# Will this change to a Trainium2 kernel pass its check?

The kernel runs 3 model parts in a row (wan, longf, mobilellm) on the 8 cores of one Trainium2 chip. It is written with Tile and Bass and kept as a source tree under src/, which a build step joins into one file. The check builds it, runs it in the instruction-level simulator with the race detector on, and compares the outputs with a reference. The source before the change passes.

## The change

~~~diff
--- a/src/common/attend.py
+++ b/src/common/attend.py
@@ -5,7 +5,7 @@
         self.q, self.keys, self.values, self.out, self.store, self.scale, self.masks = q, keys, values, out, store, scale, masks
         self.width = sum(k.shape[1] for k in keys)
 class Attend:
-    def __init__(self, kit, s, units, wide, out_bank, heat=(), refill=0):
+    def __init__(self, kit, s, units, wide, out_bank, heat=(), refill=(0, None)):
         self.refill = refill
         self.kit, self.s, self.units, self.wide, self.out_bank, self.heat = kit, s, units, wide, out_bank, heat
         self.scored, self.topped, self.exped, self.ready, self.turned, self.emptied, self.mixed = ({} for _ in range(7))
@@ -103,8 +103,8 @@
             for m in ([n] if self.wide else [0, 1] if n == 0 else [n + 1]):
                 if m <= last:
                     self.scores(m)
-            if n == self.refill:
-                self.s.refill(self.s.pe, self.scored[n])
+            if n == self.refill[0]:
+                self.s.refill(self.s.pe, self.scored[n], self.refill[1])
             if n < len(self.heat):
                 warm(self.kit, self.s, *self.heat[n])
             if 0 <= n - 1 <= last:
--- a/src/common/stream.py
+++ b/src/common/stream.py
@@ -1,11 +1,11 @@
 from src.common.arena import RING_SLOTS, SLOT_BYTES
 class Load:
-    def __init__(self, name, shape, parts):
+    def __init__(self, name, shape, parts, whole=False):
         size = 2
         for d in shape:
             size *= d
         assert size <= SLOT_BYTES, (name, size)
-        self.name, self.shape, self.parts = name, shape, parts
+        self.name, self.shape, self.parts, self.whole = name, shape, parts, whole
 PIECE = 512
 WHOLE = 1537
 def pieces(dst, src):
@@ -16,8 +16,8 @@
     size = n // parts
     at = (slice(None),) * (len(dst.shape) - 1)
     return [(dst[(*at, slice(i * size, (i + 1) * size))], src[(*at, slice(i * size, (i + 1) * size))]) for i in range(parts)]
-def block(name, src, shape):
-    return Load(name, shape, lambda view: [(view, src)])
+def block(name, src, shape, whole=False):
+    return Load(name, shape, lambda view: [(view, src)], whole)
 class Stream:
     def __init__(self, kit, loads):
         self.nc, self.slots, self.loads = kit.nc, kit.sb.ring, loads
@@ -35,7 +35,8 @@
         return flat.rearrange(f"p ({dims}) -> p {dims}", **{f"d{j}": d for j, d in enumerate(load.shape)})
     def issue(self, count=0):
         i = self.issued
-        for dst, src in (piece for pair in self.loads[i].parts(self.view(i)) for piece in pieces(*pair)):
+        load = self.loads[i]
+        for dst, src in (piece for pair in load.parts(self.view(i)) for piece in ([pair] if load.whole else pieces(*pair))):
             self.nc.sync.dma_start(out=dst, in_=src).then_inc(self.sems[i % RING_SLOTS], 16)
             count += 16
         self.issued += 1
--- a/src/wan/attention.py
+++ b/src/wan/attention.py
@@ -4,7 +4,7 @@
 from src.common.warm import warm
 from src.wan import config as C
 HEAT = ((6, 4), (7, 4), (6, 3))
-REFILL = 4
+REFILL = (4, "w_co0")
 def unit(kit, s, n):
     sb, (h, i) = kit.sb, divmod(n, C.TILES)
     o = kit.bank(6 + n % 2)[:, 0:128]
--- a/src/wan/weights.py
+++ b/src/wan/weights.py
@@ -14,13 +14,13 @@
     w_o = ins["wan_w_o"][:, :].rearrange("(g h p) c -> p g h c", h=3, p=128)
     out += [block(f"w_o{i}", w_o[:, i % 2 * 2:i % 2 * 2 + 2, i // 2, :], (2, D)) for i in range(6)]
     for name in ("cq", "co"):
-        out += [block(f"w_{name}{i}", rows(ins[f"wan_w_{name}"], 2 * i, 2), (2, D)) for i in range(6)]
+        out += [block(f"w_{name}{i}", rows(ins[f"wan_w_{name}"], 2 * i, 2), (2, D), True) for i in range(6)]
     for b, (c, n) in enumerate(UP_BLOCKS):
         out += [block(f"w_up{b}_{i}", rows(ins["wan_w_up"], 6 * i, 6)[:, :, c:c + n], (6, n)) for i in range(2)]
     w = ins["wan_w_down"]
     for half in range(2):
         cols = slice(half * HALF, (half + 1) * HALF)
-        out += [block(f"w_down{half}_{i}", rows(w, 4 * i, 4)[:, :, cols], (4, HALF)) for i in range(4)]
+        out += [block(f"w_down{half}_{i}", rows(w, 4 * i, 4)[:, :, cols], (4, HALF), True) for i in range(4)]
         last = lambda view, cols=cols: [(view[:, 0, :], w[2048:2176, cols]), (view[64:128, 1, :], w[2176:2240, cols])]
         out.append(Load(f"w_down{half}_4", (2, HALF), last))
     assert all(isinstance(x, Load) for x in out)
~~~

## Review

The diff changes Stream.issue in src/common/stream.py so that loads flagged whole send one DMA, and passes a name to refill. What do the rest of Stream, its semaphores, its waits and its refill method do with the count of issued pieces and with a third argument?

~~~text
$ cat -n src/common/stream.py | sed -n '1,80p'
1	from src.common.arena import RING_SLOTS, SLOT_BYTES
2	class Load:
3	    def __init__(self, name, shape, parts):
4	        size = 2
5	        for d in shape:
6	            size *= d
7	        assert size <= SLOT_BYTES, (name, size)
8	        self.name, self.shape, self.parts = name, shape, parts
9	PIECE = 512
10	WHOLE = 1537
11	def pieces(dst, src):
12	    n = dst.shape[-1]
13	    parts = -(-n // PIECE)
14	    if parts == 1 or n % parts or n >= WHOLE:
15	        return [(dst, src)]
16	    size = n // parts
17	    at = (slice(None),) * (len(dst.shape) - 1)
18	    return [(dst[(*at, slice(i * size, (i + 1) * size))], src[(*at, slice(i * size, (i + 1) * size))]) for i in range(parts)]
19	def block(name, src, shape):
20	    return Load(name, shape, lambda view: [(view, src)])
21	class Stream:
22	    def __init__(self, kit, loads):
23	        self.nc, self.slots, self.loads = kit.nc, kit.sb.ring, loads
24	        self.at = {load.name: i for i, load in enumerate(loads)}
25	        assert len(self.at) == len(loads)
26	        self.issued, self.released = 0, 0
27	        self.sems = [kit.tc.alloc_semaphore(f"slot{i}") for i in range(RING_SLOTS)]
28	    def view(self, i):
29	        load = self.loads[i]
30	        n = 1
31	        for d in load.shape:
32	            n *= d
33	        flat = self.slots[i % RING_SLOTS][:, 0:n]
34	        dims = " ".join(f"d{j}" for j in range(len(load.shape)))
35	        return flat.rearrange(f"p ({dims}) -> p {dims}", **{f"d{j}": d for j, d in enumerate(load.shape)})
36	    def issue(self, count=0):
37	        i = self.issued
38	        for dst, src in (piece for pair in self.loads[i].parts(self.view(i)) for piece in pieces(*pair)):
39	            self.nc.sync.dma_start(out=dst, in_=src).then_inc(self.sems[i % RING_SLOTS], 16)
40	            count += 16
41	        self.issued += 1
42	        return count
43	    def slot(self, name):
44	        return self.at[name] % RING_SLOTS
45	    def free(self, upto):
46	        ready = self.issued < min(self.at[upto] if upto else len(self.loads), self.released + RING_SLOTS)
47	        return self.issued % RING_SLOTS if ready else None
48	    def release(self, name):
49	        assert self.at[name] == self.released, (name, self.loads[self.released].name)
50	        self.released += 1
51	    def get(self, name):
52	        i = self.at[name]
53	        assert self.released <= i < self.issued, (name, i, self.released, self.issued)
54	        return self.view(i)
~~~

Stream.free at lines 45-47 of src/common/stream.py takes an upto name, bounds issue by its index, and Stream has no refill method; issue returns its count argument plus 16 for each DMA it starts. Following the name refill from the diff: where is refill defined, who calls it, with which arguments, and which of them reach free or issue?

~~~text
$ grep -rnE 'refill|REFILL|\.free\(|\.issue\(|\.release\(|RING_SLOTS|SLOT_BYTES' src
src/wan/norm.py:78:        s.refill(dve, ready, "w_o5")
src/wan/output.py:12:        s.refill(pe, ends[0])
src/wan/up.py:36:                s.refill(pe, n)
src/wan/attention.py:7:REFILL = 4
src/wan/attention.py:27:            pipe = Attend(kit, s, [unit(kit, s, n) for n in range(C.HEADS * C.TILES)], True, lambda n: 6 + n % 2, HEAT, REFILL)
src/wan/ffn.py:38:                s.refill(pe, n)
src/common/arena.py:3:RING_SLOTS, SLOT_BYTES = 17, 6144
src/common/arena.py:43:            nc.alloc_sbuf_tensor_at(f"ring{i}", [128, SLOT_BYTES // 2], BF, offset=base + i * SLOT_BYTES)
src/common/arena.py:44:            for i in range(RING_SLOTS)
src/common/arena.py:46:        at, self.of, named = RING_SLOTS * SLOT_BYTES, {}, {r[0]: r for r in rows}
src/common/lines.py:36:        stream.release(name)
src/common/lines.py:38:            self.refill()
src/common/lines.py:39:    def refill(self, line=None, n=None, upto=None):
src/common/lines.py:43:        while (slot := stream.free(upto)) is not None:
src/common/lines.py:46:            self.loaded[slot] = stream.issue(self.loaded.get(slot, 0))
src/common/lines.py:50:            slot = stream.free(None)
src/common/lines.py:51:            self.loaded[slot] = stream.issue()
src/common/stream.py:1:from src.common.arena import RING_SLOTS, SLOT_BYTES
src/common/stream.py:7:        assert size <= SLOT_BYTES, (name, size)
src/common/stream.py:27:        self.sems = [kit.tc.alloc_semaphore(f"slot{i}") for i in range(RING_SLOTS)]
src/common/stream.py:33:        flat = self.slots[i % RING_SLOTS][:, 0:n]
src/common/stream.py:39:            self.nc.sync.dma_start(out=dst, in_=src).then_inc(self.sems[i % RING_SLOTS], 16)
src/common/stream.py:44:        return self.at[name] % RING_SLOTS
src/common/stream.py:46:        ready = self.issued < min(self.at[upto] if upto else len(self.loads), self.released + RING_SLOTS)
src/common/stream.py:47:        return self.issued % RING_SLOTS if ready else None
src/common/attend.py:8:    def __init__(self, kit, s, units, wide, out_bank, heat=(), refill=0):
src/common/attend.py:9:        self.refill = refill
src/common/attend.py:106:            if n == self.refill:
src/common/attend.py:107:                self.s.refill(self.s.pe, self.scored[n])
src/longf/project.py:22:                    s.refill(pe)
src/longf/attention.py:22:                    s.refill(pe)
~~~

The definition is refill(line, n, upto) at line 39 of src/common/lines.py; it loops over stream.free(upto) and calls issue at line 46. Callers are in wan, longf and attend.py, and line 38 of lines.py itself, where a drop without hold calls it. Following those lines: what waits does refill place before a DMA overwrites a slot, and what value do readers of a slot wait for?

~~~text
$ cat -n src/common/lines.py | sed -n '1,75p'
1	from contextlib import contextmanager
2	class Line:
3	    def __init__(self, engine, sem):
4	        self.engine, self.sem, self.n = engine, sem, 0
5	    def did(self, inst, by=1):
6	        inst.then_inc(self.sem, by)
7	        self.n += by
8	        return self.n
9	    def after(self, line, n=None):
10	        self.engine.wait_ge(line.sem, line.n if n is None else n)
11	class Section:
12	    def __init__(self, kit):
13	        nc, sem = kit.nc, kit.sems
14	        self.kit, self.done, self.loaded, self.read, self.groups = kit, {}, {}, {}, {}
15	        self.pe, self.dve, self.act = Line(nc.tensor, sem["pe"]), Line(nc.vector, sem["dve"]), Line(nc.scalar, sem["act"])
16	        self.pool, self.sp = Line(nc.gpsimd, sem["pool"]), Line(nc.sync, sem["sp"])
17	    def finish(self, line, *tensors, n=None):
18	        self.done.setdefault((line.sem, line.n if n is None else n), []).extend(t[:] for t in tensors)
19	    def load(self, group, tensor, parts, engine=None):
20	        engine = engine or self.kit.nc.sync
21	        sem = self.kit.sems[group]
22	        entry = self.groups.setdefault(group, [sem, 0, []])
23	        for dst, src in parts:
24	            engine.dma_start(out=dst, in_=src).then_inc(sem, 16)
25	            entry[1] += 16
26	        entry[2].append(tensor)
27	    def weights(self, name, line=None):
28	        stream = self.kit.stream
29	        slot = stream.slot(name)
30	        if slot in self.loaded:
31	            (line or self.pe).engine.wait_ge(stream.sems[slot], self.loaded[slot])
32	        return stream.get(name)
33	    def drop(self, name, line=None, n=None, hold=False):
34	        stream, line = self.kit.stream, line or self.pe
35	        self.read[stream.slot(name)] = (line, line.n if n is None else n)
36	        stream.release(name)
37	        if not hold:
38	            self.refill()
39	    def refill(self, line=None, n=None, upto=None):
40	        stream = self.kit.stream
41	        if line:
42	            self.sp.after(line, n)
43	        while (slot := stream.free(upto)) is not None:
44	            if slot in self.read:
45	                self.sp.after(*self.read[slot])
46	            self.loaded[slot] = stream.issue(self.loaded.get(slot, 0))
47	    def prefetch(self, count):
48	        stream = self.kit.stream
49	        for _ in range(count):
50	            slot = stream.free(None)
51	            self.loaded[slot] = stream.issue()
52	    def keep(self, *names):
53	        stream = self.kit.stream
54	        for name in names:
55	            self.read[stream.slot(name)] = (self.pe, self.pe.n)
56	    def close(self):
57	        stream = self.kit.stream
58	        for slot, (line, n) in self.read.items():
59	            if slot not in self.loaded:
60	                self.finish(line, stream.slots[slot], n=n)
61	        for line in (self.pe, self.dve, self.act, self.pool, self.sp):
62	            if line.n:
63	                self.done.setdefault((line.sem, line.n), [])
64	        for sem, n, tensors in self.groups.values():
65	            self.done.setdefault((sem, n), []).extend(t[:] for t in tensors)
66	        for slot, n in self.loaded.items():
67	            self.done.setdefault((stream.sems[slot], n), []).append(stream.slots[slot][:])
68	@contextmanager
69	def section(kit, name):
70	    s = Section(kit)
71	    with kit.tc.tile_critical(name=name, done=s.done):
72	        yield s
73	        s.close()
~~~

Section.refill waits for line and for self.read[slot] when the slot has an entry; read and loaded are per Section, and weights waits the accumulated loaded count returned by issue. Hazard candidates: an unissued load at get, a lost read wait, queue blocking. From the grep hit output.py:12: what does the wan output code refill, drop and wait for?

~~~text
$ cat -n src/wan/output.py | sed -n '1,60p'
1	from src.common.base import ACT, ALU
2	from src.common.lines import section
3	from src.wan.wide import blocks, cut, turn, wide
4	ORDER = [3 * g + h for h in range(3) for g in range(4)]
5	def block(kit, k):
6	    return kit.sb[f"mix_all{k % 3}"][:, 2 * (k // 3):2 * (k // 3) + 2, :]
7	def run(kit):
8	    nc, sb = kit.nc, kit.sb
9	    with section(kit, "wan output") as s:
10	        pe, dve, act = s.pe, s.dve, s.act
11	        ends = wide(kit, s, "o", ORDER, lambda k: block(kit, k), True, 4)
12	        s.refill(pe, ends[0])
13	        for c in range(3):
14	            dve.after(pe, ends[c])
15	            dve.did(nc.vector.tensor_tensor(out=sb["x1"][:, cut(c)], in0=kit.bank(c), in1=sb["gate2"][:, cut(c)], op=ALU.mult))
16	            s.finish(dve, kit.ps[c // 2])
17	            dve.after(dve)
18	            ready = dve.did(nc.vector.tensor_tensor(out=sb["x1_b"][:, cut(c)], in0=sb["x1"][:, cut(c)], in1=sb["x_own"][:, cut(c)], op=ALU.add))
19	            pe.after(dve, ready)
20	            p = kit.bank16(3 + c)
21	            act.after(pe, turn(kit, s, c, sb["x1_b"], p))
22	            act.did(nc.scalar.activation(sb[f"x1_t{c}"][:], blocks(p), ACT.Copy))
23	            s.finish(act, kit.ps[(3 + c) // 2], sb[f"x1_t{c}"])
24	        for c in range(3):
25	            dve.did(nc.vector.tensor_tensor(out=sb["x1"][:, cut(c)], in0=sb["x1"][:, cut(c)], in1=sb["x_own"][:, cut(c)], op=ALU.add))
26	        s.finish(dve, sb["x1"], sb["x_own"], sb["gate2"])
27	        s.finish(pe, *(sb[f"mix_all{h}"] for h in range(3)), sb["brow"], sb["ones_sq"], sb["x1_b"], sb["ident"])
~~~

The previous look opened the wan output code. The diff also changes REFILL in src/wan/attention.py, which hands it to Attend at line 27. Which section does that code open, which loads does it drop or hold before and after the refill, and where is the output code entered?

~~~text
$ cat -n src/wan/attention.py | sed -n '1,60p'
1	from src.common.attend import Attend, Unit
2	from src.common.exchange import scatter
3	from src.common.lines import section
4	from src.common.warm import warm
5	from src.wan import config as C
6	HEAT = ((6, 4), (7, 4), (6, 3))
7	REFILL = 4
8	def unit(kit, s, n):
9	    sb, (h, i) = kit.sb, divmod(n, C.TILES)
10	    o = kit.bank(6 + n % 2)[:, 0:128]
11	    head = slice(h * 128, (h + 1) * 128)
12	    def store(dve):
13	        count = dve.did(dve.engine.tensor_copy(sb[f"mix{h}"][:, 2 * i:2 * i + 2, :], o.rearrange("p (r j) -> p r j", r=2)))
14	        if i == C.TILES - 1:
15	            s.finish(dve, sb[f"mix{h}"])
16	        return count
17	    return Unit(
18	        q=sb["q_t"][:, h, i * 128:(i + 1) * 128], keys=[sb["k_own"][:, h, :], sb["k_oth"][:, h, :]],
19	        values=[sb[v][:, b, head] for v in ("v_own", "v_oth") for b in range(4)],
20	        out=o, store=store,
21	    )
22	def run(kit):
23	    sb = kit.sb
24	    with scatter(kit, [(sb[f"mix_all{h}"][:], sb[f"mix{h}"][:]) for h in range(C.HEADS)], "R p S j -> S p R j"):
25	        with section(kit, "wan attention") as s:
26	            warm(kit, s, 6, 10)
27	            pipe = Attend(kit, s, [unit(kit, s, n) for n in range(C.HEADS * C.TILES)], True, lambda n: 6 + n % 2, HEAT, REFILL)
28	            pipe.run()
29	            pipe.finish(sb["q_t"], sb["k_own"], sb["k_oth"], sb["v_own"], sb["v_oth"])
~~~

The wan attention section drops no load in the lines shown and its refill runs inside Attend; the output section calls wide with True and 4 as its last two arguments, then refills after ends[0]. From the import at output.py:3: in which order does wide get and drop the w_o and later w_cq and w_co loads, and which drops are held?

~~~text
$ cat -n src/wan/wide.py | sed -n '1,50p'
1	from src.wan import config as C
2	from src.wan.bias import bias_row
3	def wide(kit, s, name, order, lhs, hold=False, tail=6):
4	    nc, views = kit.nc, {}
5	    def weights(j):
6	        if j // 2 not in views:
7	            views[j // 2] = s.weights(f"w_{name}{j // 2}")
8	        return views[j // 2]
9	    def step(j, c):
10	        w = weights(j)[:, j % 2, c * 512:(c + 1) * 512]
11	        return nc.tensor.matmul(kit.bank(c), lhsT=lhs(order[j]), rhs=w, start=False, stop=j == C.KT - 1)
12	    for c in range(3):
13	        bias_row(kit, kit.bank(c), f"b_{name}", c * 512, 512)
14	    for j in range(C.KT - tail):
15	        for c in range(3):
16	            last = step(j, c)
17	        if j % 2:
18	            s.pe.did(last)
19	            s.drop(f"w_{name}{j // 2}", hold=hold)
20	    ends = []
21	    for c in range(3):
22	        for j in range(C.KT - tail, C.KT):
23	            last = step(j, c)
24	        ends.append(s.pe.did(last))
25	    for i in range((C.KT - tail) // 2, C.KT // 2):
26	        s.drop(f"w_{name}{i}", hold=hold)
27	    return ends
28	def turn(kit, s, c, src, psum):
29	    for j in range(4):
30	        k = 4 * c + j
31	        last = kit.nc.tensor.transpose(psum[:, j * 128:(j + 1) * 128], src[:, k * 128:(k + 1) * 128], kit.sb["ident"][:])
32	    return s.pe.did(last)
33	def cut(c, n=512):
34	    return slice(c * n, (c + 1) * n)
35	def blocks(psum, n=4):
36	    return psum[:, 0:128 * n].rearrange("p (a b) -> p a b", a=n)
~~~

The wide loop holds all w_o drops under hold=True, and records the PE count per slot at lines 19 and 26, before output.py:12 refills; no drop is missing there. From the diff hunk in src/wan/weights.py: what is the whole load order, hence the index and slot of w_o5, w_cq, w_co0 and w_down, and the loads in those slots before?

~~~text
$ cat -n src/wan/weights.py | sed -n '1,40p'
1	from src.common.base import ds
2	from src.common.stream import Load, block
3	from src.wan.config import D, G, HALF, UP_BLOCKS
4	def loads(kit):
5	    ins, out = kit.ins, []
6	    rows = lambda src, k, n: src[k * 128:(k + n) * 128].rearrange("(k p) c -> p k c", p=128)
7	    def grouped(name):
8	        w = ins[f"wan_w_{name}"]
9	        return [block(f"w_{name}{i}", rows(w, 6 * i, 6), (6, G)) for i in range(2)]
10	    w_a, w_b = (ins["wan_w_mod"][:, ds(kit.pid_sp % 2 * n + at, n)] for at, n in ((0, D), (3072, 2 * D)))
11	    first = [block(f"w_mod_a{k // 2}", rows(w_a, k, n), (n, D)) for k, n in ((0, 2), (2, 1))]
12	    rest = [block(f"w_mod_b{k}", rows(w_b, k, 1), (1, 2 * D)) for k in range(3)]
13	    out += first + grouped("q") + grouped("k") + grouped("ck") + rest + grouped("v") + grouped("cv")
14	    w_o = ins["wan_w_o"][:, :].rearrange("(g h p) c -> p g h c", h=3, p=128)
15	    out += [block(f"w_o{i}", w_o[:, i % 2 * 2:i % 2 * 2 + 2, i // 2, :], (2, D)) for i in range(6)]
16	    for name in ("cq", "co"):
17	        out += [block(f"w_{name}{i}", rows(ins[f"wan_w_{name}"], 2 * i, 2), (2, D)) for i in range(6)]
18	    for b, (c, n) in enumerate(UP_BLOCKS):
19	        out += [block(f"w_up{b}_{i}", rows(ins["wan_w_up"], 6 * i, 6)[:, :, c:c + n], (6, n)) for i in range(2)]
20	    w = ins["wan_w_down"]
21	    for half in range(2):
22	        cols = slice(half * HALF, (half + 1) * HALF)
23	        out += [block(f"w_down{half}_{i}", rows(w, 4 * i, 4)[:, :, cols], (4, HALF)) for i in range(4)]
24	        last = lambda view, cols=cols: [(view[:, 0, :], w[2048:2176, cols]), (view[64:128, 1, :], w[2176:2240, cols])]
25	        out.append(Load(f"w_down{half}_4", (2, HALF), last))
26	    assert all(isinstance(x, Load) for x in out)
27	    return out
~~~

The list order gives w_mod_a 0-1, q 2-3, k 4-5, ck 6-7, mod_b 8-10, v 11-12, cv 13-14, w_o 15-20, w_cq 21-26, w_co 27-32, w_up from 33; with 17 slots w_co0 sits in slot 10. From the names of Section: which lines get, drop, hold or keep each load, touch slot semaphores, or build Attend and Stream?

~~~text
$ grep -rnE '\.drop\(|\.keep\(|\.weights\(|\.sems\b|Attend\(|Stream\(|prefetch\(|\.loaded|wide\(kit|\.ring' src
src/wan/down.py:18:            views = [s.weights(f"w_down{half}_{i}") for i in range(5)]
src/wan/down.py:28:            s.keep(*(f"w_down{half}_{i}" for i in range(5)))
src/wan/down.py:34:        views = [s.weights(f"w_down{half}_{i}") for i in range(5)]
src/wan/down.py:40:            s.drop(name, hold=half == 0)
src/wan/query.py:9:    ends = wide(kit, s, "cq", list(range(C.KT)), lambda k: sb[f"x1_t{k // 4}"][:, k % 4, :])
src/wan/output.py:11:        ends = wide(kit, s, "o", ORDER, lambda k: block(kit, k), True, 4)
src/wan/cross_output.py:14:            ends = wide(kit, s, "co", list(range(C.KT)), lambda k: sb[f"cmix{k // 4}"][:, k % 4, :], hold=True)
src/wan/mod.py:14:    views = [s.weights(n) for n in names]
src/wan/mod.py:21:        s.drop(n, hold=True)
src/wan/wide.py:3:def wide(kit, s, name, order, lhs, hold=False, tail=6):
src/wan/wide.py:7:            views[j // 2] = s.weights(f"w_{name}{j // 2}")
src/wan/wide.py:19:            s.drop(f"w_{name}{j // 2}", hold=hold)
src/wan/wide.py:26:        s.drop(f"w_{name}{i}", hold=hold)
src/wan/up.py:16:                views[b] = [s.weights(f"w_up{b}_{i}") for i in range(2)]
src/wan/up.py:42:                    s.drop(f"w_up{m // 4}_{i}", hold=m > 8)
src/wan/attention.py:27:            pipe = Attend(kit, s, [unit(kit, s, n) for n in range(C.HEADS * C.TILES)], True, lambda n: 6 + n % 2, HEAT, REFILL)
src/wan/ffn.py:18:                views[b] = [s.weights(f"w_up{b}_{i}") for i in range(2)]
src/wan/ffn.py:44:                    s.drop(f"w_up{m // 4}_{i}")
src/wan/ffn.py:58:            views = [s.weights(f"w_down{half}_{i}") for i in range(5)]
src/wan/ffn.py:68:            s.keep(*(f"w_down{half}_{i}" for i in range(5)))
src/wan/ffn.py:74:        views = [s.weights(f"w_down{half}_{i}") for i in range(5)]
src/wan/ffn.py:80:            s.drop(name, hold=half == 0)
src/wan/memkv.py:8:        w = s.weights(f"w_{name}{i}")
src/wan/memkv.py:12:        s.drop(f"w_{name}{i}", hold=True)
src/wan/qkv.py:9:    w = [s.weights(f"w_{name}{j}") for j in range(2)] if i == 0 else [kit.stream.get(f"w_{name}{j}") for j in range(2)]
src/wan/qkv.py:16:        s.drop(f"w_{name}0", hold=name == "v")
src/wan/qkv.py:17:        s.drop(f"w_{name}1", hold=name == "v")
src/mobilellm/down.py:18:            w = [s.weights(f"m_down{i}") for i in range(2)]
src/mobilellm/down.py:34:            s.drop("m_down0")
src/mobilellm/down.py:35:            s.drop("m_down1")
src/mobilellm/output.py:17:            views = [s.weights(f"m_o{r}") for r in range(6)]
src/mobilellm/output.py:25:                s.drop(f"m_o{r}")
src/mobilellm/rows.py:22:                    views[r] = s.weights(f"m_o{r}")
src/mobilellm/rows.py:28:                        s.drop(f"m_o{r}")
src/mobilellm/rows.py:79:            w = [s.weights(f"m_down{i}") for i in range(2)]
src/mobilellm/rows.py:95:            s.drop("m_down0")
src/mobilellm/rows.py:96:            s.drop("m_down1")
src/mobilellm/enter.py:23:        w = s.weights("m_qkv", s.dve)
src/mobilellm/enter.py:30:        s.drop("m_qkv", s.dve)
src/mobilellm/enter.py:37:                w = s.weights(f"m_up{k // 3}", s.dve)
(89 lines in all)
~~~

The grep printed 40 of 89 matches: s.weights at lines.py:31 waits the issued count, wan w_o and w_co drops are held, while query.py:9 leaves hold False; uses of Attend beyond wan stay unseen. Following memkv.py:12 and qkv.py:16-17, whose slots the late loads reuse: in which order are the wan sections run, and is cv dropped before attention?

~~~text
$ grep -rnE 'section\(kit|memkv|qkv\.|norm\.|attention\.|output\.|query\.|\.run\(|import .*(memkv|qkv|attention|output)|def (run|project|main|block|layer)|Attend|refill' src/wan
src/wan/down.py:17:        with section(kit, f"wan down {half} other") as s:
src/wan/down.py:32:    with section(kit, f"wan down {half} own") as s:
src/wan/norm.py:18:        with section(kit, "wan modulation a, norm") as s:
src/wan/norm.py:48:def run(kit):
src/wan/norm.py:50:    with section(kit, "wan norm turned") as s:
src/wan/norm.py:78:        s.refill(dve, ready, "w_o5")
src/wan/norm.py:90:    with section(kit, "wan rotary tables") as s:
src/wan/query.py:5:def project(kit, s, cross):
src/wan/cross.py:16:            keys = sb["memkv_all"][:, 2 * (h // 3):2 * (h // 3) + 2, h % 3, :]
src/wan/cross.py:72:                last = pe.engine.matmul(o[:, j * 128:(j + 1) * 128], lhsT=sb["memkv_all"][:, 2 * (h // 3) + t, 3 + h % 3, :], rhs=sb["p2_t"][:, 2 * h + t, :], start=t == 0, stop=t == 1)
src/wan/cross.py:76:def run(kit):
src/wan/cross.py:78:    with section(kit, "wan cross query and attention") as s:
src/wan/cross.py:104:        s.finish(s.pe, sb["memkv_all"], sb["p2"], sb["p2_t"], sb["heat"], *(sb[f"q2_t{c}"] for c in range(3)))
src/wan/output.py:5:def block(kit, k):
src/wan/output.py:7:def run(kit):
src/wan/output.py:9:    with section(kit, "wan output") as s:
src/wan/output.py:12:        s.refill(pe, ends[0])
src/wan/cross_output.py:9:def run(kit):
src/wan/cross_output.py:12:        with section(kit, "wan cross output") as s:
src/wan/plan.py:12:    ("mk", [128, G], BF, "w_qkv", "w_qkv"), ("memkv", [128, 6, 128], BF, "w_qkv", "w_attn"),
src/wan/plan.py:13:    ("memkv_all", [128, 8, 6, 128], BF, "w_qkv", "w_cross"),
src/wan/mod.py:68:        with section(kit, "wan modulation b") as s:
src/wan/mod.py:76:    with section(kit, "wan modulation spread") as s:
src/wan/wide.py:35:def blocks(psum, n=4):
src/wan/up.py:5:def block(m):
src/wan/up.py:7:def run(kit):
src/wan/up.py:9:    with section(kit, "wan up") as s:
src/wan/up.py:36:                s.refill(pe, n)
src/wan/attention.py:1:from src.common.attend import Attend, Unit
src/wan/attention.py:22:def run(kit):
src/wan/attention.py:25:        with section(kit, "wan attention") as s:
src/wan/attention.py:27:            pipe = Attend(kit, s, [unit(kit, s, n) for n in range(C.HEADS * C.TILES)], True, lambda n: 6 + n % 2, HEAT, REFILL)
src/wan/attention.py:28:            pipe.run()
src/wan/ffn.py:7:def block(m):
src/wan/ffn.py:11:    with section(kit, "wan up") as s:
src/wan/ffn.py:38:                s.refill(pe, n)
src/wan/ffn.py:57:        with section(kit, f"wan down {half} other") as s:
src/wan/ffn.py:72:    with section(kit, f"wan down {half} own") as s:
src/wan/memkv.py:5:def project(kit, s, name, psum):
src/wan/memkv.py:38:    return s.act.did(kit.nc.scalar.activation(kit.sb["memkv"][:, 3:6, :], psum.rearrange("p (a b) -> p a b", a=3), ACT.Copy))
(56 lines in all)
~~~

The plan rows place memkv and memkv_all from phase w_qkv, and w_cq and w_co use lies in the cross sections, after wan output; the exact point where cv is dropped was not shown. Line and slot counts restart at 0 per Section (lines.py:4 and 14). Following tile_critical at lines.py:71: where does lib define it, its done argument, and the semaphore reset?

~~~text
$ grep -rnE 'def tile_critical|done=|done:|sem_clear|clear_sem|reset_sem|def alloc_semaphore|critical_sem' lib/concourse
(library or docs, not printed)
~~~

The grep pointed to lib/concourse/tile_rust.pyi line 849 for tile_critical and its done argument at 854. Following that: what must hold at entry and exit of a section, who waits for a done entry, and what does it do with semaphores whose counts restart?

~~~text
$ cat -n lib/concourse/tile_rust.pyi | sed -n '845,924p'
(library or docs, not printed)
~~~

The stub lines 849-855 give only the signature of tile_critical, so its semaphore reset stays unproved. Left open from the diff: a caller of Attend with a positional integer in place of the pair, the callers that drop mod_b, v and cv in slots 8-14, and tensors placed over the ring at arena.py:43-46. Which lines show each?

~~~text
$ grep -rnE 'Attend\(|\(Attend\)|Attend\.__init__|w_mod_b|offset=|memkv import|project\(kit, s, "c[kv]"|project\(kit, s, "[qkv]"|wan[. ]+(import )?(attention|output|query|qkv|memkv|cross)|attention\.run|output\.run' src
src/wan/cross.py:4:from src.wan.query import project
src/wan/cross.py:78:    with section(kit, "wan cross query and attention") as s:
src/wan/output.py:9:    with section(kit, "wan output") as s:
src/wan/cross_output.py:12:        with section(kit, "wan cross output") as s:
src/wan/mod.py:70:            partial(kit, s, ["w_mod_b0", "w_mod_b1", "w_mod_b2"], 1, 24, cols)
src/wan/attention.py:25:        with section(kit, "wan attention") as s:
src/wan/attention.py:27:            pipe = Attend(kit, s, [unit(kit, s, n) for n in range(C.HEADS * C.TILES)], True, lambda n: 6 + n % 2, HEAT, REFILL)
src/wan/weights.py:12:    rest = [block(f"w_mod_b{k}", rows(w_b, k, 1), (1, 2 * D)) for k in range(3)]
src/wan/memkv.py:27:    project(kit, s, "ck", psum)
src/wan/memkv.py:36:    project(kit, s, "cv", psum)
src/wan/qkv.py:75:            s.act.after(s.pe, project(kit, s, "v", i, p))
src/mobilellm/attention.py:88:            pipe = Attend(kit, s, [unit(kit, n) for n in range(12)], False, bank, [(6, 3)] * 2)
src/mobilellm/attend.py:25:            pipe = Attend(kit, s, [unit(kit, n) for n in range(12)], False, bank, [(6, 3)] * 2)
src/schedule.py:13:from src.wan import attention as w_attention, bias as w_bias, cross, cross_output, down, mod, norm, output, plan as w_plan, qkv, up
src/schedule.py:54:    w_attention.run(kit)
src/schedule.py:57:    output.run(kit)
src/schedule.py:59:    cross_output.run(kit)
src/schedule.py:76:    l_output.run(kit)
src/schedule.py:95:    m_output.run(kit)
src/common/arena.py:43:            nc.alloc_sbuf_tensor_at(f"ring{i}", [128, SLOT_BYTES // 2], BF, offset=base + i * SLOT_BYTES)
src/common/arena.py:51:                self.of[name] = nc.alloc_sbuf_tensor_at(name, list(shape), dtype, offset=base + at)
src/common/arena.py:55:            self.of[name] = nc.alloc_sbuf_tensor_at(name, list(shape), dtype, offset=base + at + offset)
src/longf/attention.py:58:            pipe = Attend(kit, s, [unit(kit, s, n) for n in range(2 * C.TILES)], False, lambda n: 5 + n // 2 % 2, [(7, 3)] * 2)
src/longf/attend.py:22:            pipe = Attend(kit, s, [unit(kit, s, n) for n in range(2 * C.TILES)], False, lambda n: 5 + n // 2 % 2, [(7, 3)] * 2)
~~~

The Attend calls printed pass no seventh refill argument except src/wan/attention.py:27, so the pair default suffices. The cv and v projections are memkv.py:36 and qkv.py:75; the mod_b user is mod.py:70. The ring allocation is arena.py:43 and other tensors follow at lines 51 and 55, whose offset arithmetic was not read in full. Does the changed kernel pass the check?

## Verdict

1. The change sends each w_cq, w_co and four-row w_down load as one DMA, and stops the refill in wan attention before w_co0.
2. Count: stream.py:36-42 adds 16 per DMA issued and returns the sum; lines.py:31 waits for that sum where the same Section loaded the slot, and lines.py:67 lists it in done. One DMA gives 16 on both sides, so this is closed.
3. Late issue: weights.py puts w_co0 at index 27. output.py:12 refills without a limit after all six w_o drops, so released is 21 and the bound is 38. Indices 27-37 are issued there, before cross_output.py:14 gets w_co. The get assertion at stream.py:53 holds.
4. Overwrite: indices 27-31 use slots 10-14, whose earlier loads are mod_b2, v and cv. The old refill waited for PE scored[4] in attention; the refill at output.py:12 that now issues indices 27-31 waits for ends[0], later on PE. Indices 32-37 use slots 15, 16 and 0-3, the w_o slots, whose PE counts lines.py:35 records and lines.py:45 waits for.
5. Blocking: the SP waits in wan output name PE matmuls whose only stream loads are w_o, the wait in wan attention names scores that use none, and w_o5 at index 20 lies below the attention limit, so no cycle appears.
6. Attend calls without a refill argument get (0, None), as before in effect.
7. Weighs most, open: the lines of Tile that reset counts and order sections were not read, nor the arena offsets in full. Section.close lists the loaded slots in either section, so the run likely passes.

Forecast: passes.

## The check

~~~text
tile_stack_wan_longf_mobilellm.py: 50 modules, 2133 lines
Relative error of output 0 in the simulator: 2.557e-03
Relative error of output 1 in the simulator: 4.776e-03
Relative error of output 2 in the simulator: 6.052e-03
1 passed
~~~

## What the pass rests on

The run passed with relative errors between 2.557e-03 and 6.052e-03, so the change is safe in the simulator. The changed DMA size makes the increments per load the direct new fact: one DMA gives 16 where w_cq gave more. Following the done entries built at lines.py:66-67: what do the docs say of a done count that increments do not reach?

~~~text
$ grep -rnE 'done=|tile_critical' docs
(library or docs, not printed)
~~~

The grep pointed to docs/trainium-docs/programming-models/02-tile.md lines 118-160; line 147 says that values count from the entry of a section and that sections can share a semaphore. From those lines: what happens at build or in the run when a listed done value exceeds the increments of the section?

~~~text
$ cat -n docs/trainium-docs/programming-models/02-tile.md | sed -n '116,166p'
(library or docs, not printed)
~~~

The page says of sections with done= that values count from the section's entry, that an increment of a listed semaphore is held until the section before has completed its count, and that the compile stops when a body can be counted not to add the largest listed value. Stream.issue returns that value from the DMAs it really starts. Does the check fail if a whole load still counts as its former pieces?

The safety rests on count in Stream.issue growing by 16 for each DMA started. Section.weights waits for it where the same Section loaded the slot, and Section.close lists it in done for the ring slot. A whole w_cq or w_co load has a last dimension of 1536, which pieces would split into three, so the old count was 48 where one DMA adds 16. With the former number counted for whole loads, the listed value exceeds the increments of the section, and Tile should stop the compile; if it did not, a wait on the slot would never end.

~~~diff
--- a/src/common/stream.py
+++ b/src/common/stream.py
@@ -38,7 +38,7 @@
         load = self.loads[i]
         for dst, src in (piece for pair in load.parts(self.view(i)) for piece in ([pair] if load.whole else pieces(*pair))):
             self.nc.sync.dma_start(out=dst, in_=src).then_inc(self.sems[i % RING_SLOTS], 16)
-            count += 16
+            count += 16 * (len(pieces(dst, src)) if load.whole else 1)
         self.issued += 1
         return count
     def slot(self, name):
~~~

Refused at the build: Tile stops at the close of the first section that issues a whole load, because a listed value of a slot semaphore, likely 48, is above the 16 that the body adds.

~~~text
tile_stack_wan_longf_mobilellm.py: 50 modules, 2133 lines
E   AssertionError: tile_critical(done=...) (traced at src/common/lines.py:71): the body adds 16 to Sem122 (slot4), but done= lists 48
1 failed
~~~

## Why

In src/common/stream.py, Stream.issue adds 16 to count in the same loop that starts each DMA, so a whole load sent as one DMA counts 16. Section.close lists the count in done for the ring slot, and Section.weights waits for it where the same Section loaded the slot. The changed kernel passed; with whole loads counted by their former pieces, the build stopped at slot4, where the body added 16 and done listed 48.

The runs do not isolate the later issue of w_co loads by output.py:12, nor the reuse of slots 10-14.

In the source before the change and in the version that passed, the count grew by 16 for each DMA started; the try that listed 48 where the body added 16 was refused.

Read before the verdict: src/common/stream.py:1-80, src/common/lines.py:1-75, src/wan/output.py:1-60, src/wan/attention.py:1-60, src/wan/wide.py:1-50, src/wan/weights.py:1-40, lib/concourse/tile_rust.pyi:845-924.
